# Will this change to a Trainium2 kernel pass its check?

The kernel runs 3 model parts in a row (w2v, aftf, olmo1) on the 8 cores of one Trainium2 chip. It is written with Tile and Bass and kept as a source tree under src/, which a build step joins into one file. The check builds it, runs it in the instruction-level simulator with the race detector on, and compares the outputs with a reference. The source before the change passes.

## The change

~~~diff
--- a/src/aftf/plan.py
+++ b/src/aftf/plan.py
@@ -6,8 +6,8 @@
     "wq2": (22 * KB, (128, 8, 128), BF16, 6, 10),
     "wk2": (24 * KB, (128, 8, 128), BF16, 6, 10),
     "wv2": (20 * KB, (128, 8, 128), BF16, 6, 10),
-    "wup2": (26 * KB, (128, 8, 512), BF16, 3, 14),
-    "wdn2": (34 * KB, (128, 4, 1024), BF16, 6, 14),
+    "wup2": (26 * KB, (128, 8, 512), BF16, 12, 14),
+    "wdn2": (34 * KB, (128, 4, 1024), BF16, 12, 14),
     "wo2": (165 * KB, (128, 8, 1024), BF16, 9, 12),
     "x1_s": (123 * KB + 512, (128, 8, 64), BF16, 8, 10),
     "x1_d": (135 * KB, (128, 8, 512), BF16, 7, 10),
--- a/src/common/project.py
+++ b/src/common/project.py
@@ -39,7 +39,7 @@
     with section(K, "bias_" + p.x) as s:
         s.pool.tick(K.nc.gpsimd.tensor_tensor(out=x[:, :], in0=x[:, :], in1=after[0 : p.T, :], op=ALU.add))
         s.last(s.pool, x, after)
-def columns(K, p):
+def columns(K, p, loads=()):
     nc, a, T = K.nc, K.A, p.T
     z, h, vec = a[p.z], a[p.h], a[p.vec]
     with section(K, "columns_" + p.h) as s:
@@ -48,7 +48,10 @@
             for i, k in enumerate(chunks):
                 x = z[p.at : p.at + T, :].rearrange("p (f k) -> p f k", k=8)[:, :, k]
                 step = nc.tensor.transpose(ps[:, T * i : T * i + T], x, a["ident"][p.at : p.at + T, p.at : p.at + T])
-            clock.wait(s.pe.tick(step))
+            full = s.pe.tick(step)
+            clock.wait(full)
+            if half:
+                K.stream.put(K, s, loads, full)
             for i, k in enumerate(chunks):
                 g, b = vec[:, p.gain + k : p.gain + k + 1], vec[:, p.bias + k : p.bias + k + 1]
                 out, in_ = h[:, k, :], ps[:, T * i : T * i + T]
--- a/src/olmo1/fold.py
+++ b/src/olmo1/fold.py
@@ -1,38 +1,19 @@
 from src.common.section import section
 from src.common.types import ALU
-class Fold:
-    def __init__(self, K, c):
-        self.K, self.c, self.i, self.scaled, self.added = K, c, 0, [], []
-        self.todo = [(w, k) for w in ("up", "gate") for k in range(8)]
-    def into(self, s):
-        self.s = s
-    def step(self):
-        if self.i < len(self.todo):
-            self.scaled.append(self.scale(*self.todo[self.i]))
-        if 0 < self.i <= len(self.todo):
-            self.add(*self.todo[self.i - 1])
-        self.i += 1
-    def scale(self, w, k):
-        s, a, nc = self.s, self.K.A, self.K.nc
-        high, g, t = a[f"{w}{self.c}1"], a["vec3"], a[f"ft{self.c}{self.i % 3}"]
-        s.last(s.dve, high, g, t)
-        s.dve.wait(*self.added[-2:-1])
-        return s.dve.tick(nc.vector.tensor_scalar(out=t[:, :], in0=high[:, k, :], scalar1=g[:, 8 + k : 9 + k], scalar2=None, op0=ALU.mult))
-    def add(self, w, k):
-        s, a, nc = self.s, self.K.A, self.K.nc
-        low, g, t = a[f"{w}{self.c}0"], a["vec3"], a[f"ft{self.c}{(self.i - 1) % 3}"]
-        s.dve.wait(self.scaled[self.i - 1])
-        s.last(s.dve, low, g, t)
-        w_, gain = low[:, k, :], g[:, k : k + 1]
-        step = nc.vector.scalar_tensor_tensor(out=w_, in0=w_, scalar=gain, in1=t[:, :], op0=ALU.mult, op1=ALU.add)
-        self.added.append(s.dve.tick(step))
-def steps(K, fold, n=None):
-    left = len(fold.todo) + 1 - fold.i
-    n = left if n is None else min(n, left)
-    if not n:
-        return
-    with section(K, f"fold{fold.c}{fold.i}") as s:
-        fold.into(s)
-        for _ in range(n):
-            fold.step()
+def run(K, w, half):
+    nc, a, added = K.nc, K.A, []
+    low, high, g = a[f"{w}_l{half}"], a[f"{w}_h{half}"], a["vec3"]
+    def scale(i):
+        k, t = 4 * half + i, a[f"ft{i % 2}"]
+        s.dve.wait(*added[i - 2 : i - 1] if i > 1 else ())
+        return s.dve.tick(nc.vector.tensor_scalar(out=t[:, :], in0=high[:, i, :], scalar1=g[:, 8 + k : 9 + k], scalar2=None, op0=ALU.mult))
+    with section(K, f"fold_{w}{half}") as s:
+        scaled = scale(0)
+        for i in range(4):
+            then = scale(i + 1) if i < 3 else None
+            s.dve.wait(scaled)
+            x, gain = low[:, i, :], g[:, 4 * half + i : 4 * half + i + 1]
+            added.append(s.dve.tick(nc.vector.scalar_tensor_tensor(out=x, in0=x, scalar=gain, in1=a[f"ft{i % 2}"][:, :], op0=ALU.mult, op1=ALU.add)))
+            scaled = then
+        s.last(s.dve, low, high, g, a["ft0"], a["ft1"])
 
--- a/src/olmo1/gateup.py
+++ b/src/olmo1/gateup.py
@@ -9,8 +9,8 @@
             ps, sg = a.pair[j], a[f"sg{j}"]
             for i, w in enumerate(("gate", "up")):
                 for c in range(8):
-                    piece = a[f"{w}{half}0"]
-                    lhsT = piece[:, c, :].rearrange("p (m j) -> p m j", j=4)[:, :, 2 * (q % 2) + j]
+                    piece = a[f"{w}_l{c // 4}"]
+                    lhsT = piece[:, c % 4, 512 * half : 512 * half + 512].rearrange("p (m j) -> p m j", j=4)[:, :, 2 * (q % 2) + j]
                     s.last(s.pe, piece)
                     step = nc.tensor.matmul(ps[:, i, 0:256], lhsT=lhsT, rhs=z[:, :, 32 * c : 32 * c + 32], start=c == 0, stop=c == 7)
                 full = s.pe.tick(step)
--- a/src/olmo1/load.py
+++ b/src/olmo1/load.py
@@ -6,9 +6,10 @@
 def gate_up(K, *names):
     loads = []
     for n in names:
-        c, h, src = int(n[-2]), int(n[-1]), K.ins["olmo1_w_" + n[:-2]]
-        rows = src[1024 * h : 1024 * h + 1024, 512 * c : 512 * c + 512]
-        loads.append((K.A[n], K.A[n][:, :, :], rows.rearrange("(p k) n -> p k n", k=8)))
+        w, h, k = n[:-3], "lh".index(n[-2]), 4 * int(n[-1])
+        rows = K.ins["olmo1_w_" + w][1024 * h : 1024 * h + 1024, :].rearrange("(p k) n -> p k n", k=8)
+        for c in range(k, k + 4, 2):
+            loads.append((K.A[n], K.A[n][:, c - k : c - k + 2, :], rows[:, c : c + 2, :]))
     return loads
 def down(K, *names):
     loads = []
--- a/src/olmo1/plan.py
+++ b/src/olmo1/plan.py
@@ -1,13 +1,11 @@
 from src.common.types import BF16, F32
 KB = 1024
-AT = {"gate00": 0, "gate01": 8, "up00": 46, "up01": 54, "gate10": 16, "gate11": 86, "up10": 8, "up11": 54}
-SPAN = {"gate00": (3, 15), "up00": (3, 15), "gate01": (3, 6), "up01": (3, 6), "gate10": (13, 16), "up10": (8, 16), "gate11": (13, 16), "up11": (8, 16)}
+AT = {"gate_l0": (0, 3, 16), "gate_l1": (8, 4, 16), "up_l0": (46, 3, 16), "up_l1": (54, 3, 16), "up_h0": (26, 3, 6), "up_h1": (34, 6, 6), "gate_h0": (26, 9, 11), "gate_h1": (86, 13, 15)}
 DOWN = {"dn00": (70, 13), "dn01": (78, 13), "dn10": (165, 16), "dn11": (26, 16)}
 PLAN = {
-    **{n: (o * KB, (128, 8, 512), BF16, *SPAN[n]) for n, o in AT.items()},
+    **{n: (o * KB, (128, 4, 1024), BF16, since, until) for n, (o, since, until) in AT.items()},
     **{n: (o * KB, (128, 2, 2048), BF16, since, 17) for n, (o, since) in DOWN.items()},
-    **{f"ft0{i}": ((16 + i) * KB, (128, 512), BF16, 6, 12) for i in range(3)},
-    **{f"ft1{i}": ((102 + i) * KB, (128, 512), BF16, 9, 16) for i in range(3)},
+    **{f"ft{i}": ((16 + 2 * i) * KB, (128, 1024), BF16, 6, 15) for i in range(2)},
     "z3_s": (67 * KB, (128, 8, 32), BF16, 15, 16),
     "z3_d": (135 * KB, (128, 8, 256), BF16, 11, 16),
     **{f"hid3_s{q}": ((62 + q) * KB, (128, 2, 256), BF16, 16, 17) for q in range(4)},
--- a/src/schedule.py
+++ b/src/schedule.py
@@ -38,7 +38,7 @@
         rest = qkv.Rest(K, load.project(K) + load.kept(K) + load.up(K) + load.down(K) + load.after(K) + olmo1_load.vectors(K))
         attend.steps(K, both, 12, rest, head=lambda s: w2v_enter.tiles(K, s))
         scatter(K, "mixA_d", "mixA_s")
-        attend.steps(K, both, 3, rest, kept=attend.FLIPS, loads={0: aftf_load.up(K) + olmo1_load.gate_up(K, "up00", "up01")})
+        attend.steps(K, both, 3, rest, kept=attend.FLIPS, loads={0: olmo1_load.gate_up(K, "up_l0", "up_h0", "up_l1", "gate_l0")})
         project.matmuls(K, A)
         project.statistics(K, A)
         aftf_load.columns(K)
@@ -49,8 +49,9 @@
         project.bias(K, A)
         tables.load(K, ACTF.Gelu_apprx_tanh)
         olmo1_load.cast(K)
-        mlp.run(K, A, range(4), range(4), dve=False, loads=olmo1_load.gate_up(K, "gate00", "gate01") + aftf_load.early(K) + aftf_load.positions(K) + aftf_load.after(K))
-        olmo1_fold.steps(K, olmo1_fold.Fold(K, 0))
+        mlp.run(K, A, range(4), range(4), dve=False, loads=olmo1_load.gate_up(K, "up_h1", "gate_l1") + aftf_load.early(K) + aftf_load.positions(K) + aftf_load.after(K))
+        olmo1_fold.run(K, "up", 0)
+        olmo1_fold.run(K, "up", 1)
         scatter(K, "pA_d0", "pA_s0")
         mlp.run(K, A, downs=range(4, 8), dve=False)
         pA = scatter(K, "pA_d1", "pA_s1", later=True)
@@ -72,11 +73,12 @@
         x1()
         gather(K, "hB_d", "hB_s")
         project.bias(K, B)
-        mix.run(K, aftf_load.late(K)[1:])
+        mix.run(K)
         scatter(K, "mix2_d", "mix2_s")
         tables.load(K, ACTF.Gelu_apprx_tanh)
-        mlp.run(K, B, (0, 1))
-        project.matmuls(K, P, aftf_load.down(K) + olmo1_load.gate_up(K, "up11"))
+        olmo1_fold.run(K, "gate", 0)
+        mlp.run(K, B, (0, 1), loads=aftf_load.late(K)[1:])
+        project.matmuls(K, P, aftf_load.up(K) + aftf_load.down(K))
         project.statistics(K, P)
         project.norm(K, P)
         mlp.run(K, B, (2,))
@@ -87,12 +89,13 @@
         mlp.run(K, B, (3,), (0, 1), dve=False)
     with exchange.round_of(K, 7, "p2_0_d0", "p2_0_d1", "z3_d", "pB_d0", "pB_d1", "y0_root", "y1_root0"):
         stores.send_stripes(K, a["y0_root"], w2v.A.stripes, a["yA"])
-        mlp.run(K, C, range(4), range(4), loads=olmo1_load.gate_up(K, "gate10"))
+        mlp.run(K, C, range(4), range(4), loads=olmo1_load.gate_up(K, "gate_h1"))
         scatter(K, "p2_0_d0", "p2_0_s0")
         mlp.run(K, C, downs=range(4, 8))
         scatter(K, "p2_0_d1", "p2_0_s1")
-        mlp.run(K, B, downs=(2, 3, 4))
-        finish.run(K, C, ("stg2", 2), olmo1_load.gate_up(K, "up10", "gate11"))
+        olmo1_fold.run(K, "gate", 1)
+        mlp.run(K, B, downs=(2, 3, 4), dve=False)
+        finish.run(K, C, ("stg2", 2), olmo1_load.down(K, "dn00"))
         olmo1_enter.run(K, a["y2"])
         mlp.run(K, B, downs=(5, 6))
         olmo1_enter.columns(K)
@@ -100,16 +103,12 @@
         mlp.run(K, B, downs=(7,))
         mlp.run(K, D, range(4))
         tables.load(K, ACTF.Silu)
-        fold = olmo1_fold.Fold(K, 1)
-        olmo1_fold.steps(K, fold, 9)
         z3()
         scatter(K, "pB_d0", "pB_s0")
         scatter(K, "pB_d1", "pB_s1")
         stores.send_rows(K, a["y1_root0"], a["y2"][0:32, :])
-        gateup.quarter(K, 0, olmo1_load.down(K, "dn00", "dn01", "dn10", "dn11"))
-        olmo1_fold.steps(K, fold, 4)
+        gateup.quarter(K, 0, olmo1_load.down(K, "dn01", "dn10", "dn11"))
         gateup.quarter(K, 1)
-        olmo1_fold.steps(K, fold)
         finish.run(K, B)
     names = ("p2_1_d0", "p2_1_d1", "p3_d0", "p3_d1", "y0_root", "y1_root1", "y2_root0", "y2_root1")
     with exchange.round_of(K, 8, *names):
~~~

## Review

The change moves wup2, wdn2 and the gate and up weights to new spans, adds a loads argument to columns in src/common/project.py, and rewrites fold.py. What does the schedule call, and where do the loads and folds stand?

~~~text
$ cat -n src/schedule.py | sed -n '1,80p'
1	from src.aftf import enter, mix, near
2	from src.aftf import groups as aftf_groups
3	from src.aftf import load as aftf_load
4	from src.aftf import plan as aftf_plan
5	from src.common import arena, consts, exchange, finish, mlp, project, stores, tables
6	from src.common.context import Kernel
7	from src.common.types import ACTF
8	from src.olmo1 import down, gateup
9	from src.olmo1 import enter as olmo1_enter
10	from src.olmo1 import fold as olmo1_fold
11	from src.olmo1 import load as olmo1_load
12	from src.olmo1 import plan as olmo1_plan
13	from src.w2v import attend, load, qkv
14	from src.w2v import enter as w2v_enter
15	from src.w2v import config as w2v
16	from src.w2v import plan as w2v_plan
17	from src.w2v.groups import GROUP
18	PLAN = {**consts.PLAN, **w2v_plan.PLAN, **aftf_plan.PLAN, **olmo1_plan.PLAN}
19	def run(tc, ins, outs):
20	    nc = tc.nc
21	    with nc.sbuf_tensor("arena", [128, arena.SIZE // 4], arena.F32) as slab:
22	        K = Kernel(tc, ins, outs, arena.Arena(nc, slab, PLAN))
23	        with tc.manual_schedule():
24	            stages(K)
25	def stages(K):
26	    a, load_ = K.A, K.stream.issue
27	    A, B, (C, D), P = GROUP["A"], GROUP["B"], aftf_groups.STRIPES, aftf_groups.PROJECT
28	    load_(K, "first", load.first(K))
29	    load.entered(K)
30	    consts.make(K)
31	    qkv.zeros(K)
32	    load_(K, "late_rows", load.late_rows(K) + aftf_load.rows(K))
33	    K.read_rank()
34	    with exchange.round_of(K, 5, "h0_1", "mixA_d", "hA_d", "pA_d0", "pA_d1"):
35	        w2v_enter.rows_first(K)
36	        gather(K, "h0_1", "h0_s")
37	        both = attend.Attend(K, (w2v.A, w2v.B))
38	        rest = qkv.Rest(K, load.project(K) + load.kept(K) + load.up(K) + load.down(K) + load.after(K) + olmo1_load.vectors(K))
39	        attend.steps(K, both, 12, rest, head=lambda s: w2v_enter.tiles(K, s))
40	        scatter(K, "mixA_d", "mixA_s")
41	        attend.steps(K, both, 3, rest, kept=attend.FLIPS, loads={0: aftf_load.up(K) + olmo1_load.gate_up(K, "up00", "up01")})
42	        project.matmuls(K, A)
43	        project.statistics(K, A)
44	        aftf_load.columns(K)
45	        project.norm(K, A)
46	        project.columns(K, A)
47	        gather(K, "hA_d", "hA_s")
48	        attend.steps(K, both, 5, rest)
49	        project.bias(K, A)
50	        tables.load(K, ACTF.Gelu_apprx_tanh)
51	        olmo1_load.cast(K)
52	        mlp.run(K, A, range(4), range(4), dve=False, loads=olmo1_load.gate_up(K, "gate00", "gate01") + aftf_load.early(K) + aftf_load.positions(K) + aftf_load.after(K))
53	        olmo1_fold.steps(K, olmo1_fold.Fold(K, 0))
54	        scatter(K, "pA_d0", "pA_s0")
55	        mlp.run(K, A, downs=range(4, 8), dve=False)
56	        pA = scatter(K, "pA_d1", "pA_s1", later=True)
57	        attend.steps(K, both, 6, rest)
58	        pA()
59	    with exchange.round_of(K, 6, "mixB_d", "x1_d", "hB_d", "mix2_d", "h2_d0", "h2_d1"):
60	        scatter(K, "mixB_d", "mixB_s")
61	        finish.run(K, A, ("stg2", 0), aftf_load.late(K)[:1])
62	        enter.run(K, a["yA"])
63	        project.columns(K, aftf_groups.ENTER)
64	        x1 = gather(K, "x1_d", "x1_s", later=True)
65	        enter.residual(K, a["yA"])
66	        project.matmuls(K, B)
67	        near.weigh(K)
68	        project.statistics(K, B)
69	        near.flip(K)
70	        project.norm(K, B)
71	        project.columns(K, B)
72	        x1()
73	        gather(K, "hB_d", "hB_s")
74	        project.bias(K, B)
75	        mix.run(K, aftf_load.late(K)[1:])
76	        scatter(K, "mix2_d", "mix2_s")
77	        tables.load(K, ACTF.Gelu_apprx_tanh)
78	        mlp.run(K, B, (0, 1))
79	        project.matmuls(K, P, aftf_load.down(K) + olmo1_load.gate_up(K, "up11"))
80	        project.statistics(K, P)
~~~

In lines 1 to 80, attend.steps at line 41 carries aftf_load.up and the first weights, mlp.run at line 52 the gate weights, mix.run at line 75 late(K)[1:]. The folds stand after line 52. What does src/common/arena.py do with an offset, a since and an until?

~~~text
$ cat -n src/common/arena.py | sed -n '1,80p'
1	from src.common.types import BF16, F32
2	SIZE = 207 * 1024
3	PAIRS = 4
4	ROOT = {"y0_root": [1280, 1024], "y1_root0": [256, 1024], "y1_root1": [256, 1024], "y2_root0": [256, 1536], "y2_root1": [256, 512]}
5	def width(shape, dtype):
6	    n = 4 if dtype == F32 else 2
7	    for d in shape[1:]:
8	        n *= d
9	    return n
10	def check(plan):
11	    rows = [(o, o + width(s, t), a, b, n) for n, (o, s, t, a, b) in plan.items()]
12	    for i, (lo, hi, a, b, n) in enumerate(rows):
13	        assert hi <= SIZE and lo % 32 == 0, f"{n} ends at {hi}"
14	        for lo2, hi2, a2, b2, n2 in rows[:i]:
15	            assert hi <= lo2 or hi2 <= lo or b < a2 or b2 < a, f"{n} and {n2} share bytes in stages {max(a, a2)}..{min(b, b2)}"
16	class Arena:
17	    def __init__(self, nc, slab, plan):
18	        check(plan)
19	        base = nc.lookup_mloc(slab).addr
20	        self.t = {n: nc.alloc_sbuf_tensor_at(n, list(s), t, offset=base + o) for n, (o, s, t, _, _) in plan.items()}
21	        for name, shape in ROOT.items():
22	            self.t[name] = nc.dram_tensor(name, shape, BF16)
23	        self.pair = [nc.alloc_psum_tensor(f"pair{i}", [128, 2, 512], F32) for i in range(PAIRS)]
24	    def __getitem__(self, name):
25	        return self.t[name]
26	    def bank(self, i):
27	        return self.pair[i // 2][:, i % 2, :]
28	    def half(self, i):
29	        return self.pair[i // 2][:, i % 2, :].bitcast(BF16)
~~~

Arena.check at lines 14 and 15 asserts that spans sharing bytes have disjoint stages, both ends included. Which aftf plan entries exist with which offsets and stages?

~~~text
$ grep -rnE 'KB|range\(.*BF16|F32,|BF16,' src/aftf/plan.py
1:from src.common.types import BF16, F32
2:KB = 1024
4:    "pos": (42 * KB, (128, 4, 512), BF16, 6, 9),
5:    "nearT": (156 * KB + 256, (128, 1280), BF16, 8, 10),
6:    "wq2": (22 * KB, (128, 8, 128), BF16, 6, 10),
7:    "wk2": (24 * KB, (128, 8, 128), BF16, 6, 10),
8:    "wv2": (20 * KB, (128, 8, 128), BF16, 6, 10),
9:    "wup2": (26 * KB, (128, 8, 512), BF16, 3, 14),
10:    "wdn2": (34 * KB, (128, 4, 1024), BF16, 6, 14),
11:    "wo2": (165 * KB, (128, 8, 1024), BF16, 9, 12),
12:    "x1_s": (123 * KB + 512, (128, 8, 64), BF16, 8, 10),
13:    "x1_d": (135 * KB, (128, 8, 512), BF16, 7, 10),
14:    "heT": (62 * KB, (128, 512), BF16, 10, 10),
15:    "hvT": (63 * KB, (128, 512), BF16, 10, 10),
16:    "sig": (64 * KB, (128, 512), BF16, 10, 10),
17:    "heN": (65 * KB, (128, 4, 128), BF16, 10, 10),
18:    "hvN": (66 * KB, (128, 4, 128), BF16, 10, 10),
19:    "rden": (114 * KB, (128, 512), F32, 10, 10),
20:    "mix2_s": (119 * KB, (128, 8, 64), BF16, 10, 12),
21:    "mix2_d": (120 * KB, (128, 8, 64), BF16, 10, 12),
22:    "xC": (110 * KB, (64, 1024), F32, 8, 15),
23:    "zg2": (205 * KB, (64, 1024), BF16, 8, 15),
24:    **{f"h2_s{h}": (124 * KB + 512 + 512 * h, (128, 8, 32), BF16, 12, 14) for h in range(2)},
25:    **{f"h2_d{h}": ((127 + 4 * h) * KB, (128, 8, 256), BF16, 10, 14) for h in range(2)},
26:    **{f"hid2_{h}": ((155 + 2 * h) * KB, (128, 4, 256), BF16, 14, 14) for h in range(2)},
27:    **{f"p2_{h}_s{j}": ((165 + 8 * h + 2 * j) * KB, (128, 8, 128), BF16, 14, 15) for h in range(2) for j in range(2)},
28:    **{f"p2_{h}_d{j}": ((169 + 8 * h + 2 * j) * KB, (128, 8, 128), BF16, 13, 15) for h in range(2) for j in range(2)},
29:    "y2": (42 * KB, (64, 1024), BF16, 15, 17),
30:    "bo2": (199 * KB, (64, 1024), BF16, 5, 8),
31:    "bd2": (201 * KB, (64, 1024), BF16, 5, 15),
32:    "vec2": (197 * KB + 160, (128, 40), F32, 0, 15),
33:    "rows2": (34 * KB, (1, 4992), BF16, 0, 5),
34:    "stg2": (197 * KB + 512, (128, 3, 16), F32, 4, 15),
35:    "negmax": (198 * KB + 512, (128, 8), F32, 0, 10),
36:    "bkrow": (198 * KB + 128, (1, 128), BF16, 0, 10),
~~~

Arena.check covers the joined plan of consts, w2v, aftf and olmo1. Which tiles does the w2v plan put between 0 and 102 KB, and until which stage?

~~~text
$ cat -n src/w2v/plan.py | sed -n '1,70p'
1	from src.common.types import BF16, F32
2	KB = 1024
3	PLAN = {
4	    **{f"xt{t}": ((46 + 2 * t) * KB, (128, 1024), BF16, 0, 0) for t in range(5)},
5	    "xe1": (56 * KB, (80, 1024), BF16, 0, 0),
6	    "sq": (147 * KB + 512, (128, 4, 1024), BF16, 0, 0),
7	    "h0_s": (58 * KB, (128, 8, 80), BF16, 0, 1),
8	    "h0_0": (0, (128, 8, 640), BF16, 0, 2),
9	    "h0_1": (10 * KB, (128, 8, 640), BF16, 0, 2),
10	    "wq1": (121 * KB, (128, 8, 128), BF16, 0, 2),
11	    "wk1": (123 * KB, (128, 8, 128), BF16, 0, 2),
12	    "wv1": (125 * KB, (128, 8, 128), BF16, 0, 2),
13	    "vT": (190 * KB, (128, 640), BF16, 1, 2),
14	    "qA": (135 * KB, (128, 512), BF16, 0, 6),
15	    "qB": (136 * KB, (128, 768), BF16, 0, 6),
16	    "kT0": (137 * KB + 512, (128, 1280), BF16, 0, 6),
17	    "kT1": (156 * KB + 256, (128, 1280), BF16, 0, 7),
18	    "v": (140 * KB, (128, 10, 128), BF16, 0, 6),
19	    "p0": (142 * KB + 512, (128, 640), BF16, 2, 6),
20	    "p1": (142 * KB + 1792, (128, 640), BF16, 2, 6),
21	    "p2": (142 * KB + 3072, (128, 640), BF16, 2, 6),
22	    "p3": (142 * KB + 4352, (128, 640), BF16, 2, 6),
23	    **{f"pT{i}": ((181 * KB, 147 * KB + 512)[i // 2] + 4480 * (i % 2), (128, 5, 448), BF16, 2, 6) for i in range(4)},
24	    "wo1": (70 * KB, (128, 8, 1024), BF16, 0, 7),
25	    "wup1": (86 * KB, (128, 8, 512), BF16, 0, 9),
26	    "wdn1": (94 * KB, (128, 4, 1024), BF16, 0, 11),
27	    "xA": (102 * KB, (64, 1024), F32, 0, 8),
28	    "xB": (106 * KB, (96, 1024), F32, 0, 13),
29	    "xAb": (110 * KB, (64, 1024), BF16, 0, 5),
30	    "xBb": (195 * KB, (96, 1024), BF16, 0, 9),
31	    "mixA_s": (114 * KB, (128, 8, 64), BF16, 2, 4),
32	    "mixA_d": (115 * KB, (128, 8, 64), BF16, 0, 4),
33	    "mixB_s": (116 * KB, (128, 8, 96), BF16, 3, 7),
34	    "mixB_d": (117 * KB + 512, (128, 8, 96), BF16, 0, 7),
35	    "hA_s": (121 * KB, (128, 8, 64), BF16, 4, 6),
36	    "hB_s": (122 * KB, (128, 8, 96), BF16, 7, 9),
37	    "hA_d": (127 * KB, (128, 8, 512), BF16, 0, 6),
38	    "hB_d": (143 * KB, (128, 8, 768), BF16, 7, 9),
39	    "hidA": (159 * KB, (128, 4, 512), BF16, 6, 6),
40	    "hidB": (159 * KB, (128, 4, 768), BF16, 9, 11),
41	    **{f"pA_s{h}": (165 * KB + 4096 * h, (128, 8, 256), BF16, 6, 8) for h in range(2)},
42	    **{f"pA_d{h}": (173 * KB + 4096 * h, (128, 8, 256), BF16, 0, 8) for h in range(2)},
43	    **{f"pB_s{h}": (181 * KB + 6144 * h, (128, 8, 384), BF16, 11, 13) for h in range(2)},
44	    **{f"pB_d{h}": (143 * KB + 6144 * h, (128, 8, 384), BF16, 11, 13) for h in range(2)},
45	    "yA": (193 * KB, (64, 1024), BF16, 8, 10),
46	    "yB": (195 * KB, (96, 1024), BF16, 13, 14),
47	    "rows0": (22 * KB, (1, 2304), BF16, 0, 0),
48	    "rows1": (27 * KB, (1, 2688), BF16, 0, 1),
49	    "vec0": (198 * KB + 576, (128, 18), F32, 0, 2),
50	    "vec1": (197 * KB, (128, 40), F32, 0, 13),
51	    "bo1": (66 * KB, (1, 1024), BF16, 0, 7),
52	    "bd1": (68 * KB, (96, 1024), BF16, 0, 13),
53	    "st1": (62 * KB + 512, (128, 6, 16), F32, 0, 1),
54	    "stg1": (197 * KB + 768, (128, 2, 16), F32, 4, 13),
55	    "att1": (63 * KB, (128, 22, 4), F32, 2, 6),
56	    "zg": (64 * KB, (96, 1024), BF16, 4, 7),
57	}
~~~

The plan is a static table. Where are the stream's put and issue, and section, last, wait and tick defined?

~~~text
$ grep -rnE '^class |def |^PLAN|^    \".*KB|stream' src/common
src/common/warm.py:2:def matmuls(K, ps, n):
src/common/warm.py:7:def run(K, n):
src/common/section.py:3:def whole(t):
src/common/section.py:5:class Clock:
src/common/section.py:6:    def __init__(self, section, engine, sem):
src/common/section.py:8:    def tick(self, step):
src/common/section.py:12:    def wait(self, *marks):
src/common/section.py:17:class Section:
src/common/section.py:18:    def __init__(self, nc, sems, done):
src/common/section.py:23:    def free(self, mark, *tensors):
src/common/section.py:25:    def last(self, clock, *tensors):
src/common/section.py:28:    def close(self):
src/common/section.py:35:def section(K, name):
src/common/arena.py:5:def width(shape, dtype):
src/common/arena.py:10:def check(plan):
src/common/arena.py:16:class Arena:
src/common/arena.py:17:    def __init__(self, nc, slab, plan):
src/common/arena.py:24:    def __getitem__(self, name):
src/common/arena.py:26:    def bank(self, i):
src/common/arena.py:28:    def half(self, i):
src/common/stream.py:3:class Stream:
src/common/stream.py:4:    def __init__(self, tc):
src/common/stream.py:7:    def put(self, K, s, loads, *marks):
src/common/stream.py:18:    def issue(self, K, name, loads):
src/common/stream.py:21:def folded(K, name, src, k=8):
src/common/stream.py:24:def blocked(K, name, src):
src/common/tables.py:2:def load(K, func):
src/common/mlp.py:3:def chunks(T):
src/common/mlp.py:6:class Banks:
src/common/mlp.py:7:    def __init__(self, K, s):
src/common/mlp.py:9:    def take(self, n):
src/common/mlp.py:13:    def give(self, mark):
src/common/mlp.py:16:def up(K, s, p, banks, tiles):
src/common/mlp.py:31:def down(K, s, p, banks, tiles, dve=True):
src/common/mlp.py:49:def run(K, p, ups=(), downs=(), loads=(), dve=True):
src/common/mlp.py:56:                    K.stream.put(K, s, loads, (s.pe, 1))
src/common/project.py:4:def matmuls(K, p, loads=()):
src/common/project.py:16:                    K.stream.put(K, s, loads, s.pe.tick(mm))
src/common/project.py:19:def statistics(K, p):
src/common/project.py:31:def norm(K, p):
(75 lines in all)
~~~

With the new table, 26 KB holds up_h0 in 3 to 6, gate_h0 in 9 to 11, wup2 in 12 to 14, dn11 in 16 to 17; 34 KB holds rows2 to 5, up_h1 in 6, wdn2 in 12 to 14; no pair collides in Arena.check. Stages order nothing at run time. What do waits, ticks and last do?

~~~text
$ cat -n src/common/section.py | sed -n '1,60p'
1	from contextlib import contextmanager
2	ENGINES = ("tensor", "scalar", "vector", "gpsimd")
3	def whole(t):
4	    return t[tuple(slice(None) for _ in t.shape)]
5	class Clock:
6	    def __init__(self, section, engine, sem):
7	        self.section, self.engine, self.sem, self.n, self.seen = section, engine, sem, 0, {}
8	    def tick(self, step):
9	        step.then_inc(self.sem, 1)
10	        self.n += 1
11	        return self, self.n
12	    def wait(self, *marks):
13	        for clock, n in marks:
14	            if clock.section is self.section and self.seen.get(clock, 0) < n:
15	                self.seen[clock] = n
16	                self.engine.wait_ge(clock.sem, n)
17	class Section:
18	    def __init__(self, nc, sems, done):
19	        self.done, self.at_end, self.loads = done, {}, {}
20	        self.sp = Clock(self, nc.sync, None)
21	        self.clocks = [Clock(self, getattr(nc, e), sem) for e, sem in zip(ENGINES, sems)]
22	        self.pe, self.act, self.dve, self.pool = self.clocks
23	    def free(self, mark, *tensors):
24	        self.done.setdefault((mark[0].sem, mark[1]), []).extend(map(whole, tensors))
25	    def last(self, clock, *tensors):
26	        for t in tensors:
27	            self.at_end[clock, t.name] = t
28	    def close(self):
29	        for (clock, _), t in self.at_end.items():
30	            self.free((clock, clock.n), t)
31	        for c in self.clocks:
32	            if c.n:
33	                self.done.setdefault((c.sem, c.n), [])
34	@contextmanager
35	def section(K, name):
36	    done = {}
37	    with K.nc.named_scope(name), K.tc.tile_critical(name=name, done=done):
38	        s = Section(K.nc, K.sems, done)
39	        yield s
40	        s.close()
~~~

On which queue does a load go, and what does it wait for?

~~~text
$ cat -n src/common/stream.py | sed -n '1,40p'
1	from src.common.section import section, whole
2	RING = 8
3	class Stream:
4	    def __init__(self, tc):
5	        self.ring = [tc.alloc_semaphore(f"load{i}") for i in range(RING)]
6	        self.turn = 0
7	    def put(self, K, s, loads, *marks):
8	        s.sp.wait(*marks)
9	        for tensor, dst, src, *slow in loads:
10	            sem = self.ring[self.turn % RING]
11	            n = s.loads.get(sem.num, 0)
12	            if self.turn >= RING:
13	                K.nc.sync.wait_ge(sem, n)
14	            s.loads[sem.num] = n + 16
15	            K.nc.sync.dma_start(out=dst, in_=src, allow_slow_non_contiguous=bool(slow)).then_inc(sem, 16)
16	            s.done.setdefault((sem, n + 16), []).append(whole(tensor))
17	            self.turn += 1
18	    def issue(self, K, name, loads):
19	        with section(K, "load_" + name) as s:
20	            self.put(K, s, loads)
21	def folded(K, name, src, k=8):
22	    t = K.A[name]
23	    return t, whole(t), K.ins[src][:, :].rearrange("(p k) n -> p k n", k=k)
24	def blocked(K, name, src):
25	    t = K.A[name]
26	    return t, whole(t), K.ins[src][:, :].rearrange("(k p) n -> p k n", p=128)
~~~

The put on lines 7 to 17 of src/common/stream.py takes a ring of 8 semaphores, waits on sync, once turn has reached 8, for the section's own count n of the same semaphore, and files each tensor under (sem, n + 16). The load lists are built in load modules. What do aftf_load.up, down, early and late hold, in what order?

~~~text
$ cat -n src/aftf/load.py | sed -n '1,60p'
1	from src.aftf.config import BA, BK, BM, BQ, BUP, BV, GA, GM
2	from src.common import vectors
3	from src.common.section import section
4	from src.common.stream import blocked, folded
5	ROW = {"g_a": 0, "b_a": 1024, "g_m": 2048, "b_m": 3072, "b_mup": 4096, "b_q": 4608, "b_k": 4736, "b_v": 4864}
6	COLUMNS = ((GA, 0, 8, 8), (BA, 1024, 8, 8), (GM, 2048, 8, 8), (BM, 3072, 8, 8), (BUP, 4096, 1, 4), (BQ, 4608, 1, 1), (BK, 4736, 1, 1), (BV, 4864, 1, 1))
7	def rows(K):
8	    return [vectors.row(K, "rows2", "aftf_" + n, c) for n, c in ROW.items()]
9	def columns(K):
10	    nc, a = K.nc, K.A
11	    with section(K, "vectors_aftf") as s:
12	        ps, c = a.bank(5)[:, 0:39], ROW["b_k"]
13	        s.dve.wait(s.pe.tick(vectors.flip(K, ps, a["rows2"], COLUMNS)))
14	        nc.vector.tensor_copy(a["bkrow"][:, :], a["rows2"][:, c : c + 128])
15	        s.dve.tick(nc.vector.tensor_copy(a["vec2"][:, 0:39], ps))
16	        s.last(s.pe, a["rows2"], a["ones"])
17	        s.last(s.dve, a["rows2"], a["bkrow"], a["vec2"], a.pair[2])
18	def after(K):
19	    return [(K.A[n], K.A[n][:, :], K.ins["aftf_" + src][:].unsqueeze(0).broadcast_to([64, 1024])) for n, src in (("bo2", "b_o"), ("bd2", "b_mdown"))]
20	def positions(K):
21	    return [blocked(K, "pos", "aftf_pos")]
22	def early(K):
23	    return [folded(K, f"w{n}2", "aftf_w_" + n) for n in "kvq"]
24	def up(K):
25	    return [folded(K, "wup2", "aftf_w_mup")]
26	def down(K):
27	    return [blocked(K, "wdn2", "aftf_w_mdown")]
28	def late(K):
29	    t, src = K.A["wo2"], K.ins["aftf_w_o"][:, :].rearrange("(k p) n -> p k n", p=128)
30	    return [(t, t[:, :, c : c + 512], src[:, :, c : c + 512]) for c in (0, 512)]
~~~

The line 52 section now carries 10 loads instead of 8, so it wraps. A new hazard: the shown lines of the change never load gate_h0, which olmo1_fold.run(K, "gate", 0) reads. Which places in src/ call gate_up, columns or put?

~~~text
$ grep -rnE 'gate_up|columns\(K|stream\.(put|issue)|olmo1_w_|getattr|\.ins\[' src
src/olmo1/gateup.py:18:                    K.stream.put(K, s, loads, full)
src/olmo1/enter.py:13:def columns(K):
src/olmo1/load.py:3:    return [(t, t[:, :].rearrange("p (h k) -> p h k", h=2), K.ins["olmo1_g_m"][:].rearrange("(h p k) -> p h k", h=2, k=8))]
src/olmo1/load.py:6:def gate_up(K, *names):
src/olmo1/load.py:9:        c, h, src = int(n[-2]), int(n[-1]), K.ins["olmo1_w_" + n[:-2]]
src/olmo1/load.py:17:        rows = K.ins["olmo1_w_down"][512 * c : 512 * c + 512, :].rearrange("(p j) n -> p j n", j=4)
src/schedule.py:26:    a, load_ = K.A, K.stream.issue
src/schedule.py:41:        attend.steps(K, both, 3, rest, kept=attend.FLIPS, loads={0: aftf_load.up(K) + olmo1_load.gate_up(K, "up00", "up01")})
src/schedule.py:44:        aftf_load.columns(K)
src/schedule.py:46:        project.columns(K, A)
src/schedule.py:52:        mlp.run(K, A, range(4), range(4), dve=False, loads=olmo1_load.gate_up(K, "gate00", "gate01") + aftf_load.early(K) + aftf_load.positions(K) + aftf_load.after(K))
src/schedule.py:63:        project.columns(K, aftf_groups.ENTER)
src/schedule.py:71:        project.columns(K, B)
src/schedule.py:79:        project.matmuls(K, P, aftf_load.down(K) + olmo1_load.gate_up(K, "up11"))
src/schedule.py:84:            project.columns(K, p)
src/schedule.py:90:        mlp.run(K, C, range(4), range(4), loads=olmo1_load.gate_up(K, "gate10"))
src/schedule.py:95:        finish.run(K, C, ("stg2", 2), olmo1_load.gate_up(K, "up10", "gate11"))
src/schedule.py:98:        olmo1_enter.columns(K)
src/common/section.py:21:        self.clocks = [Clock(self, getattr(nc, e), sem) for e, sem in zip(ENGINES, sems)]
src/common/stream.py:23:    return t, whole(t), K.ins[src][:, :].rearrange("(p k) n -> p k n", k=k)
src/common/stream.py:26:    return t, whole(t), K.ins[src][:, :].rearrange("(k p) n -> p k n", p=128)
src/common/mlp.py:56:                    K.stream.put(K, s, loads, (s.pe, 1))
src/common/project.py:16:                    K.stream.put(K, s, loads, s.pe.tick(mm))
src/common/project.py:42:def columns(K, p):
src/common/vectors.py:2:    t, v = K.A[name], K.ins[src]
src/common/finish.py:23:            K.stream.put(K, s, loads if h else (), full)
src/aftf/mix.py:34:        K.stream.put(K, s, loads, full)
src/aftf/load.py:9:def columns(K):
src/aftf/load.py:19:    return [(K.A[n], K.A[n][:, :], K.ins["aftf_" + src][:].unsqueeze(0).broadcast_to([64, 1024])) for n, src in (("bo2", "b_o"), ("bd2", "b_mdown"))]
src/aftf/load.py:29:    t, src = K.A["wo2"], K.ins["aftf_w_o"][:, :].rearrange("(k p) n -> p k n", p=128)
src/build.py:6:module's names by string (globals(), getattr on a module), assignments to another module's names.
src/build.py:52:            if ours and (n not in self.tree.body or getattr(n, "level", 0)):
src/build.py:85:        at = f"{path_of(self.name)}:{getattr(n, 'lineno', 0)}"
src/build.py:116:            outer = [*a.defaults, *filter(None, a.kw_defaults), *getattr(n, "decorator_list", ())]
src/build.py:117:            outer += [x for x in (*(y.annotation for y in args), getattr(n, "returns", None)) if x]
src/shards.py:8:SPEC |= {"olmo1_w_gate": COLS, "olmo1_w_up": COLS, "olmo1_w_down": ROWS}
src/w2v/enter.py:40:        sent = row_columns(K, s, x)
src/w2v/enter.py:106:def row_columns(K, s, ready):
src/w2v/attend.py:125:                K.stream.put(K, s, loads[i], (s.pe, s.pe.n))
src/w2v/load.py:12:    x, xt = K.ins["w2v_x"], [K.A[f"xt{t}"] for t in range(5)]
(44 lines in all)
~~~

The grep shows put sites but no load of gate_h0, and the diff adds none. If gate_h0 has no writer and its bytes at 26 KB were last written as up_h0, which check in the library, build or simulator, looks at such a read?

~~~text
$ grep -rnE 'never written|uninitiali[sz]ed|unwritten|another tensor|stale read|not been written|last written' lib/concourse
(library or docs, not printed)
~~~

bass_interp_rust.pyi line 461 says that reads of bytes last written through another tensor raise by default. What do lines 448 to 470 of the simulator's stub, found by the grep of lib/concourse, say of the condition for such a read?

~~~text
$ cat -n lib/concourse/bass_interp_rust.pyi | sed -n '448,470p'
(library or docs, not printed)
~~~

Does a name built in pieces, or another literal, write gate_h0 in src/, and which lines name a tile of the gate and up weights?

~~~text
$ grep -rnE 'gate|"up|_h[01{]' src
src/olmo1/gateup.py:7:    with section(K, f"gateup{q}") as s:
src/olmo1/gateup.py:10:            for i, w in enumerate(("gate", "up")):
src/olmo1/plan.py:3:AT = {"gate00": 0, "gate01": 8, "up00": 46, "up01": 54, "gate10": 16, "gate11": 86, "up10": 8, "up11": 54}
src/olmo1/plan.py:4:SPAN = {"gate00": (3, 15), "up00": (3, 15), "gate01": (3, 6), "up01": (3, 6), "gate10": (13, 16), "up10": (8, 16), "gate11": (13, 16), "up11": (8, 16)}
src/olmo1/fold.py:6:        self.todo = [(w, k) for w in ("up", "gate") for k in range(8)]
src/olmo1/load.py:6:def gate_up(K, *names):
src/schedule.py:8:from src.olmo1 import down, gateup
src/schedule.py:41:        attend.steps(K, both, 3, rest, kept=attend.FLIPS, loads={0: aftf_load.up(K) + olmo1_load.gate_up(K, "up00", "up01")})
src/schedule.py:52:        mlp.run(K, A, range(4), range(4), dve=False, loads=olmo1_load.gate_up(K, "gate00", "gate01") + aftf_load.early(K) + aftf_load.positions(K) + aftf_load.after(K))
src/schedule.py:79:        project.matmuls(K, P, aftf_load.down(K) + olmo1_load.gate_up(K, "up11"))
src/schedule.py:90:        mlp.run(K, C, range(4), range(4), loads=olmo1_load.gate_up(K, "gate10"))
src/schedule.py:95:        finish.run(K, C, ("stg2", 2), olmo1_load.gate_up(K, "up10", "gate11"))
src/schedule.py:109:        gateup.quarter(K, 0, olmo1_load.down(K, "dn00", "dn01", "dn10", "dn11"))
src/schedule.py:111:        gateup.quarter(K, 1)
src/schedule.py:117:        gateup.quarter(K, 2)
src/schedule.py:118:        gateup.quarter(K, 3)
src/aftf/mix.py:36:        top = s.dve.tick(nc.vector.tensor_reduce(out=m[:, 4:5], in_=k, axis=AX.X, op=ALU.max, negate=True))
src/aftf/mix.py:49:        gate = s.act.tick(nc.scalar.activation(out=sig[:, :], in_=q, func=ACTF.Sigmoid, bias=vec[:, BQ : BQ + 1], scale=1.0))
src/aftf/mix.py:50:        s.dve.wait(part, gate)
src/aftf/near.py:11:            s.act.wait(s.dve.tick(nc.vector.tensor_reduce(out=m[:, t : t + 1], in_=pos[:, t, :], axis=AX.X, op=ALU.max, negate=True)))
src/shards.py:8:SPEC |= {"olmo1_w_gate": COLS, "olmo1_w_up": COLS, "olmo1_w_down": ROWS}
src/w2v/attend.py:71:    top = s.dve.tick(nc.vector.tensor_reduce(out=st[:, 0:1], in_=pair[:, :, 0:320], axis=AX.XY, op=ALU.max, negate=True))
~~~

No line in src/ outside the diff names gate_h0. What does the check report for fold_gate0, which reads gate_h0 without any load of it?

## Verdict

1. The change cuts gate and up into low/high tiles of four k chunks, folds gate in the second and third rounds, moves wup2 and wdn2, and gives project.columns a loads argument.
2. Plan: at 26 KB up_h0 (3-6), gate_h0 (9-11), wup2 (12-14) and dn11 (16-17) are disjoint, as are rows2, up_h1 and wdn2 at 34 KB, and wup1 and gate_h1 at 86 KB; Arena.check raises nothing there.
3. Ring: line 52 now issues 2+2+3+1+2 = 10 loads on 8 semaphores; stream.py line 13 waits for 16 before the second use, so this closes.
4. Fold: scale(i) waits for added[i-2], add(i) for scaled, so ft0 and ft1 are safe.
5. Weighs most: gate_h0. The new load lists name up_l0, up_h0, up_l1, gate_l0, up_h1, gate_l1 and gate_h1. The grep over src/ shows no other gate_up call, and no columns call passes loads.
6. The fold of gate 0 after line 77 reads gate_h0 at 26 KB, where up_h0 was last written. The simulator's default check raises on bytes of another tensor. Whether the build refuses first stayed open; that is unlikely.

Forecast: bad read.

## The check

~~~text
tile_stack_w2v_aftf_olmo1.py: 39 modules, 1448 lines
E   concourse.bass_interp.WorkerFailure: Worker process crashed during simulation: 1 (exit code 1), 2 (exit code 1), 3 (exit code 1), 4 (exit code 1), 5 (exit code 1), 6 (exit code 1), 7 (exit code 1), 8 (exit code 1)
E   Worker 1 raised RuntimeError: Attempt to read data for sbuf tensor timed_kernel/gate_h0_211 (id: 124) accessed memory that's potentially conflicting with
E     - timed_kernel/up_h0_209 (debug: Some(OpDebugInfo(OpDebugInfoData { op_name: None, tensorizer_id: None, filename: Some("tile_stack_w2v_aftf_olmo1.py"), lineno: Some(423), bass_funcname: Some("common_arena__Arena.__init__"), kernel_name: Some("test_tile_stack_w2v_aftf_olmo1:timed_kernel"), 
E    [len(self.mem_ids) = 150]
E   caused by RuntimeError: in instruction I-1936: OpDebugInfo(OpDebugInfoData { op_name: None, tensorizer_id: None, filename: Some("tile_stack_w2v_aftf_olmo1.py"), lineno: Some(783), bass_funcname: Some("olmo1_fold__run.<locals>.scale"), kernel_name: Some("test_tile_stack_w2v_aftf_olmo1:timed_kernel/fold_gate0"), 
E   (The other workers' errors are in this exception's `raised`, and on stderr.)
1 failed
~~~

## Finding the cause

The run reports that fold_gate0's scale read gate_h0 where up_h0 was last written. In the changed src/schedule.py, which section between fold_up0 and fold_gate0 could carry the missing load, and how do its lines read now?

~~~text
$ cat -n src/schedule.py | sed -n '50,92p'
50	        tables.load(K, ACTF.Gelu_apprx_tanh)
51	        olmo1_load.cast(K)
52	        mlp.run(K, A, range(4), range(4), dve=False, loads=olmo1_load.gate_up(K, "up_h1", "gate_l1") + aftf_load.early(K) + aftf_load.positions(K) + aftf_load.after(K))
53	        olmo1_fold.run(K, "up", 0)
54	        olmo1_fold.run(K, "up", 1)
55	        scatter(K, "pA_d0", "pA_s0")
56	        mlp.run(K, A, downs=range(4, 8), dve=False)
57	        pA = scatter(K, "pA_d1", "pA_s1", later=True)
58	        attend.steps(K, both, 6, rest)
59	        pA()
60	    with exchange.round_of(K, 6, "mixB_d", "x1_d", "hB_d", "mix2_d", "h2_d0", "h2_d1"):
61	        scatter(K, "mixB_d", "mixB_s")
62	        finish.run(K, A, ("stg2", 0), aftf_load.late(K)[:1])
63	        enter.run(K, a["yA"])
64	        project.columns(K, aftf_groups.ENTER)
65	        x1 = gather(K, "x1_d", "x1_s", later=True)
66	        enter.residual(K, a["yA"])
67	        project.matmuls(K, B)
68	        near.weigh(K)
69	        project.statistics(K, B)
70	        near.flip(K)
71	        project.norm(K, B)
72	        project.columns(K, B)
73	        x1()
74	        gather(K, "hB_d", "hB_s")
75	        project.bias(K, B)
76	        mix.run(K)
77	        scatter(K, "mix2_d", "mix2_s")
78	        tables.load(K, ACTF.Gelu_apprx_tanh)
79	        olmo1_fold.run(K, "gate", 0)
80	        mlp.run(K, B, (0, 1), loads=aftf_load.late(K)[1:])
81	        project.matmuls(K, P, aftf_load.up(K) + aftf_load.down(K))
82	        project.statistics(K, P)
83	        project.norm(K, P)
84	        mlp.run(K, B, (2,))
85	        for p in (C, D):
86	            project.columns(K, p)
87	            gather(K, p.hd, p.h)
88	        project.bias(K, P)
89	        mlp.run(K, B, (3,), (0, 1), dve=False)
90	    with exchange.round_of(K, 7, "p2_0_d0", "p2_0_d1", "z3_d", "pB_d0", "pB_d1", "y0_root", "y1_root0"):
91	        stores.send_stripes(K, a["y0_root"], w2v.A.stripes, a["yA"])
92	        mlp.run(K, C, range(4), range(4), loads=olmo1_load.gate_up(K, "gate_h1"))
~~~

Line 72 of src/schedule.py, project.columns(K, B), stands between fold_up0 on line 53 and fold_gate0 on line 79 and passes no loads, although the change gave columns that argument. Does the kernel pass once that line loads gate_h0?

The message names gate_h0 read by scale in fold_gate0, over bytes last written as up_h0. src/olmo1/plan.py places both at 26 KB, up_h0 in stages 3 to 6 and gate_h0 in 9 to 11. Line 41 of src/schedule.py loads up_h0, and fold_up0 on line 53 consumes it. No load list names gate_h0, so olmo1_fold.run(K, "gate", 0) on line 79 finds the old weights. The change added loads to project.columns, and a put behind the second half's transposes, but line 72 and the other columns calls pass nothing. Line 72 lies after the last use of up_h0 and before the fold.

~~~diff
--- a/src/schedule.py
+++ b/src/schedule.py
@@ -69,7 +69,7 @@
         project.statistics(K, B)
         near.flip(K)
         project.norm(K, B)
-        project.columns(K, B)
+        project.columns(K, B, olmo1_load.gate_up(K, "gate_h0"))
         x1()
         gather(K, "hB_d", "hB_s")
         project.bias(K, B)
~~~

The two moves of gate_h0 go out on the sync queue in columns_hB_s, after fold_up0, and fold_gate0 waits for them. The read check then finds gate_h0's own bytes, and the kernel likely passes with outputs equal to the reference within tolerance.

~~~text
tile_stack_w2v_aftf_olmo1.py: 39 modules, 1448 lines
Relative error of output 0 in the simulator: 3.680e-03
Relative error of output 1 in the simulator: 4.888e-03
Relative error of output 2 in the simulator: 5.939e-03
1 passed
~~~

## Why

The changed src/olmo1/plan.py places up_h0 (stages 3 to 6) and gate_h0 (stages 9 to 11) at 26 KB. The changed src/schedule.py loads up_h0 on line 41, but no load list names gate_h0. The change gave project.columns a loads argument, yet line 72 passed none. So olmo1_fold.run(K, "gate", 0) on line 79 read bytes last written as up_h0, and the run stopped in scale of fold_gate0, naming both tiles. With line 72 changed only to load gate_h0, the kernel passed.

In the source before the change and in the version that passed, load lists ahead of each fold name every gate and up tile that the fold reads; in the version that failed, gate_h0 was missing, although the stages of the tiles sharing its bytes were disjoint.

Read before the verdict: src/schedule.py:1-80, src/common/arena.py:1-80, src/w2v/plan.py:1-70, src/common/section.py:1-60, src/common/stream.py:1-40, src/aftf/load.py:1-60, lib/concourse/bass_interp_rust.pyi:448-470.
